# Will this change to a Trainium2 kernel pass its check?

The kernel runs 3 model parts in a row (ditxl, bertb, codegen350) on the 8 cores of one Trainium2 chip. It is written with Tile and Bass and kept as a source tree under src/, which a build step joins into one file. The check builds it, runs it in the instruction-level simulator with the race detector on, and compares the outputs with a reference. The source before the change passes.

## The change

~~~diff
--- a/src/bertb/ff.py
+++ b/src/bertb/ff.py
@@ -2,15 +2,15 @@
 from src.common.norm_t import Norm, affine, center, copies, mean_pe, scaled, variance
 from src.common.stream import RING
 from src.bertb import config as c
-UP, DOWN, STATS = (0, 3, 1), (4, 5), (6, 7)
+UP, DOWN, STATS = (4, 5, 6), (7, 0), (4, 5)
 PER = c.HC // 3
 def up(k):
     t, s, pe, act = k.t, k.s, k.pe, k.act
     pe.wait_ge(s.rows_u, 16)
     at = lambda q, i: k.bank(UP[q])[:, c.L * i : c.L * i + c.L]
     for q in range(3):
-        if q:
-            pe.wait_ge(s.up_act, 7 + q)
+        if q == 2:
+            pe.wait_ge(s.bo_dve, 5)
         for i in range(PER):
             m = PER * q + i
             pe.matmul(at(q, i), t.b_up[:], t.ident[: c.HC, m : m + 1].to_broadcast([c.HC, c.L]), start=i == 0, stop=False, skip_group_check=True)
@@ -31,11 +31,13 @@
 def residual(k):
     t, s, dve = k.t, k.s, k.dve
     dve.wait_ge(s.bo_dve, 12)
-    dve.tensor_tensor(t.b_x1b[:], t.b_x1[:], t.b_cols[:, c.B_DOWN : c.B_DOWN + 6].unsqueeze(2).to_broadcast([128, c.KC, c.L]), ALU.add).then_inc(s.bd_dve, 1)
+    dve.tensor_tensor(t.b_xb[:], t.b_x1[:], t.b_cols[:, c.B_DOWN : c.B_DOWN + 6].unsqueeze(2).to_broadcast([128, c.KC, c.L]), ALU.add).then_inc(s.bd_dve, 1)
 def down(k):
     t, s, pe, dve = k.t, k.s, k.pe, k.dve
     for q in range(3):
         pe.wait_ge(s.bu_act, q + 1)
+        if q == 0:
+            pe.wait_ge(s.up_act, 10)
         for n in ((0, 1), (2,), (3,))[q]:
             n = c.WDN[n]
             pe.wait_ge(k.ring[n % RING], 16 * (n // RING + 1))
@@ -51,7 +53,7 @@
         dve.wait_ge(s.bd_pe, g + 1)
         f = slice(3 * g, 3 * g + 3)
         out = k.bank(DOWN[g])[:, : 3 * c.L].rearrange("p (f l) -> p f l", l=c.L)
-        dve.tensor_tensor(t.b_r[:, f, :], out, t.b_x1b[:, f, :], ALU.add).then_inc(s.bd_dve, 1)
+        dve.tensor_tensor(t.b_r[:, f, :], out, t.b_xb[:, f, :], ALU.add).then_inc(s.bd_dve, 1)
 def ln(k):
     t, s = k.t, k.s
     return Norm(t.b_r[:], t.b_rb[:], t.b_c[:], t.b_sq[:], t.b_rstd[:], t.b_t[:], t.eps5[:], c.D, STATS, (s.bd_pe, s.bd_dve, s.bd_act), {"pe": 2, "dve": 1, "act": 0})
--- a/src/bertb/heads.py
+++ b/src/bertb/heads.py
@@ -4,7 +4,7 @@
 from src.ditxl.config import NT as N
 BASE = dict(pe=4 * N + 4, max=2 * N, row=4, exp=2 * N, pv=2, mix=4)
 O_BANKS = (6, 7)
-def run(k, between):
+def run(k, between, *fillers):
     t, s, pe = k.t, k.s, k.pe
     a = attn.Heads(c.NT, c.E, c.AUG, c.SCALE, qkv.BANKS, O_BANKS, (t.b_qT0, t.b_qT1), (t.b_kT0, t.b_kT1), t.b_vA, t.b_pT, t.b_nmax, t.b_rec, t.b_mix, BASE)
     pe.wait_ge(s.bq_act, 2)
@@ -16,5 +16,5 @@
         attn.s_tile(k, a, 0, i), attn.maximum(k, a, 0, i)
     between()
     attn.row(k, a, 0, 0)
-    attn.second_half(k, a)
+    attn.second_half(k, a, *fillers)
 
--- a/src/bertb/plan.py
+++ b/src/bertb/plan.py
@@ -18,7 +18,7 @@
 def over_wo(at):
     return run(at, ("b_wdn1", DN, BF, "upc", "bdn"), ("b_wdn2", DN, BF, "upc", "bdn"), ("b_out", [L, D], BF, "bout", "bout"))
 def over_up(at):
-    return run(at, ("b_hid", [128, HC, L], BF, "bup", "bdn"), ("b_x1b", [128, KC, L], F32, "bup", "bdn"))
+    return run(at, ("b_hid", [128, HC, L], BF, "bup", "bdn"))
 def acts(at):
     ch = [128, KC, L]
     return run(
@@ -28,7 +28,7 @@
         ("b_vT", [128, T], BF, "bqkv", "bqkv"), ("b_vA", [128, NT, 2, E + 1], BF, "upc", "battn"),
         ("b_nmax", [128, 2 * NT], BF, "battn", "battn"), ("b_rec", [128, NT, 1], F32, "battn", "battn"),
         ("b_mix", [128, NT, 128], BF, "battn", "battn"), ("b_mr", [L, 8, 128], BF, "upc", "boproj"), ("b_mT", ch, BF, "boproj", "boproj"),
-        ("b_xb", ch, F32, "bqkv", "boproj"), ("b_r", ch, F32, "boproj", "bdn"), ("b_rb", ch, BF, "boproj", "bdn"), ("b_c", ch, BF, "boproj", "bdn"),
+        ("b_xb", ch, F32, "bqkv", "bdn"), ("b_r", ch, F32, "boproj", "bdn"), ("b_rb", ch, BF, "boproj", "bdn"), ("b_c", ch, BF, "boproj", "bdn"),
         ("b_sq", ch, BF, "boproj", "bdn"), ("b_rstd", [128, L], F32, "boproj", "bdn"), ("b_t", ch, BF, "boproj", "bdn"),
         ("b_x1", ch, BF, "boproj", "bdn"), ("b_y", ch, BF, "bdn", "bout"),
     )
--- a/src/codegen350/qkv.py
+++ b/src/codegen350/qkv.py
@@ -2,7 +2,7 @@
 from src.common.kernel import ALU
 from src.common.norm_t import Norm, affine, center, mean_pe, scaled, variance
 from src.codegen350 import config as c
-BANKS = {"q": 0, "k": 4, "v": 5, "qr": 1, "kr": 2}
+BANKS = {"q": 4, "k": 6, "v": 7, "qr": 0, "kr": 6}
 STATS = (6, 7)
 def hand_over(k):
     k.pool.wait_ge(k.s.bd_dve, 11)
--- a/src/codegen350/rot.py
+++ b/src/codegen350/rot.py
@@ -40,6 +40,7 @@
     for i in range(4):
         h, r = i // 2, i % 2
         dve.tensor_copy(t.c_rot4[:, i, 64 * r : 64 * r + 64], t.c_rot[:, 64 * h : 64 * h + 64]).then_inc(s.cr_dve, 1)
-    dve.memset(t.c_p[:], 0.0).then_inc(s.cr_dve, 1)
-COLUMNS, ROT = 19, 28
+def zeros(k):
+    k.dve.memset(k.t.c_p[:], 0.0).then_inc(k.s.cr_dve, 1)
+COLUMNS, ROT = 19, 27
 
--- a/src/ditxl/down.py
+++ b/src/ditxl/down.py
@@ -24,11 +24,10 @@
         mm.then_inc(s.dn_pe, 1)
         dve.wait_ge(s.dn_pe, 9 * u + m + 1)
         dve.tensor_copy(t.d_part[:, :, m, :], ps.rearrange("p (s l) -> p s l", s=8)).then_inc(s.dn_dve, 1)
-        if m % 3 == 2:
-            p = m // 3
-            k.pool.wait_ge(s.dn_dve, 9 * u + m + 1)
-            f = slice(m - 2, m + 1)
-            exchange.scatter(k, (t.d_pr0, t.d_pr1)[u][:, :, f, :], t.d_part[:, :, f, :], getattr(s, f"x_ff_{u}{p}"), "R p S m l -> S p R m l", s.sent_ff)
+def send(k, u, p):
+    t, s, f = k.t, k.s, slice(3 * p, 3 * p + 3)
+    k.pool.wait_ge(s.dn_dve, 9 * u + 3 * p + 3)
+    exchange.scatter(k, (t.d_pr0, t.d_pr1)[u][:, :, f, :], t.d_part[:, :, f, :], getattr(s, f"x_ff_{u}{p}"), "R p S m l -> S p R m l", s.sent_ff)
 def residual(k, u):
     t, dve = k.t, k.dve
     dve.tensor_tensor(t.d_r[:, u], t.d_r[:, u], t.d_mbd[:].unsqueeze(2).to_broadcast([128, c.KC, c.L]), ALU.add).then_inc(k.s.rd_dve, 1)
--- a/src/ditxl/out.py
+++ b/src/ditxl/out.py
@@ -1,7 +1,7 @@
 from src.common import exchange
 from src.common.kernel import BF
 from src.ditxl import config as c
-BANKS = ((0, 4), (1, 2))
+BANKS = ((4, 5), (1, 2))
 def rows(k, u):
     t, s, pe, act = k.t, k.s, k.pe, k.act
     pe.wait_ge(s.rd_dve, 10 * u + 10)
--- a/src/schedule.py
+++ b/src/schedule.py
@@ -35,7 +35,6 @@
     mod.second_total(k, 4)
     own.own_rows(k, 4)
     bqkv.columns(k, 4)
-    warm(k, 6, 4)
     oproj.project(k, 0), oproj.ln2_start(k, 0), oproj.ln2_end(k, 0), oproj.send_h2(k, 0)
     oproj.project(k, 1)
     up.up(k, 0)
@@ -46,75 +45,70 @@
     up.up(k, 2)
     bqkv.fixed(k)
     down.residual(k, 0)
-    down.down(k, 0, 0, 6)
-    down.down(k, 0, 6, 9)
+    down.down(k, 0, 0, 3), down.send(k, 0, 0)
+    down.down(k, 0, 3, 6), down.send(k, 0, 1)
+    down.down(k, 0, 6, 7)
     down.total(k, 0, 0), bqkv.hand_over(k, 0)
+    down.down(k, 0, 7, 8)
     down.total(k, 0, 1), bqkv.hand_over(k, 1)
+    down.down(k, 0, 8, 9), down.send(k, 0, 2)
+    rot.ranks(k), rot.masks(k), rot.rotation(k, 3)
     for m in range(2):
         up.late(k, m, m + 1), up.gelu(k, 1, m, m + 1)
     k.act.preload_act_table_set("natural_log_exp_and_others")
+    k.pe.wait_ge(k.s.cr_dve, rot.COLUMNS)
 def bertb(k):
     bqkv.products(k), bqkv.empty(k)
-    bheads.run(k, lambda: (down.total(k, 0, 2), boproj.residual(k)))
+    bheads.run(k, lambda: (down.total(k, 0, 2), boproj.residual(k)), lambda: up.late(k, 2, 3, 0, 3), lambda: up.late(k, 2, 3, 3, 6), lambda: up.late(k, 2, 3, 6))
     boproj.send_mix(k, 8)
-    up.late(k, 2, 3)
-    k.pe.wait_ge(k.s.up_act, 6)
-    up.late(k, 3, 1)
     k.pe.wait_ge(k.s.at_mix, 8)
-    keys.turns(k, 0, (0, 4, 5))
+    k.pe.wait_ge(k.s.up_act, 7)
+    keys.turns(k, 0, (6, 7, 2))
+    boproj.project(k)
     keys.turned(k, k.pe, 3)
-    boproj.project(k)
-    k.pe.wait_ge(k.s.up_act, 7)
-    up.late(k, 4, 2, 0, 4)
+    up.late(k, 3, 1, 0, 4)
     boproj.ln_start(k)
-    up.late(k, 4, 2, 4)
+    up.late(k, 3, 1, 4)
     boproj.ln_end(k)
-    warm(k, 0, 6)
-    rot.ranks(k), rot.masks(k)
+    up.late(k, 4, 0)
     k.act.preload_act_table(ACT.Gelu_apprx_tanh)
-    up.gelu(k, 1, 2, 3), up.gelu(k, 1, 3, 1), up.gelu(k, 1, 4, 2)
+    up.gelu(k, 1, 2, 3), up.gelu(k, 1, 3, 1), up.gelu(k, 1, 4, 0)
     ff.up(k), ff.residual(k)
     k.act.preload_act_table_set("natural_log_exp_and_others")
-    k.pe.wait_ge(k.s.up_act, 10)
+    ff.down(k)
     down.down(k, 1, 0, 1)
-    k.pe.wait_ge(k.s.bu_act, 2)
+    ff.ln_start(k)
     down.down(k, 1, 1, 2)
-    ff.down(k)
-    ff.ln_start(k)
-    warm(k, 0, 2)
-    ff.ln_end(k)
+    ff.ln_end(k), rot.zeros(k)
     cqkv.hand_over(k)
     k.pool.wait_ge(k.s.x_hand_c, exchange.RECV)
-    k.pe.wait_ge(k.s.dn_dve, 11)
-    keys.turns(k, 3, (0, 3))
-    keys.turned(k, k.pe, 5)
+    down.down(k, 1, 2, 3), down.send(k, 1, 0)
+    keys.turns(k, 3, (6, 7, 0))
+    down.down(k, 1, 3, 5)
+    k.pe.wait_ge(k.s.bd_act, 4)
     out.rows(k, 0)
-    down.down(k, 1, 2, 7)
-    rot.rotation(k, 5)
-    k.pe.wait_ge(k.s.bd_act, 5)
-    k.pe.wait_ge(k.s.ro_act, 1)
-    keys.turns(k, 5, (6, 7, 0))
-    k.pe.wait_ge(k.s.cr_dve, rot.COLUMNS)
-    bout.rows(k, 5)
-    keys.turned(k, k.pe, 8)
+    keys.turned(k, k.pe, 6)
     down.residual(k, 1)
 def codegen350(k):
     cqkv.ln_start(k)
-    down.down(k, 1, 7, 8)
+    down.down(k, 1, 5, 6), down.send(k, 1, 1)
     cqkv.ln_end(k)
     k.pe.wait_ge(k.s.cl_act, 2)
-    k.pe.wait_ge(k.s.dn_dve, 16)
-    keys.turns(k, 8, (6, 7, 2))
-    down.down(k, 1, 8, 9)
-    k.pe.wait_ge(k.s.br_act, 1)
-    k.pe.wait_ge(k.s.cr_dve, rot.ROT)
+    k.pe.wait_ge(k.s.dn_dve, 15)
+    keys.turns(k, 6, (6, 7, 2))
     k.pe.wait_ge(k.s.ro_act, 2)
-    keys.turned(k, k.pe, 11)
-    k.pe.wait_ge(k.s.dn_dve, 18)
+    keys.turned(k, k.pe, 8)
     cqkv.products(k)
-    keys.turns(k, 11, (6,))
+    keys.turns(k, 9, (5, 1, 3))
+    keys.turned(k, k.pe, 9)
+    down.down(k, 1, 6, 7)
+    k.pe.wait_ge(k.s.cq_act, 2)
+    bout.rows(k, 7)
+    keys.turned(k, k.pe, 12)
+    down.down(k, 1, 7, 9), down.send(k, 1, 2)
 def codegen350_scores(k):
     k.act.preload_act_table(ACT.Gelu_apprx_tanh)
+    k.pe.wait_ge(k.s.dn_dve, 17)
     cff.up(k, 0, 2)
     keys.turned(k, k.pe, 12)
     scores.scores(k)
~~~

## Review

The diff drops the tile b_x1b and makes ff.residual write b_xb, whose lifetime in src/bertb/plan.py grows from boproj to bdn. Which tiles lie beside b_xb in that plan, and until which phase does each neighbour live?

~~~text
$ cat -n src/bertb/plan.py | sed -n '1,60p'
1	from concourse import mybir
2	from src.common.arena import run
3	from src.bertb.config import D, E, FF, HC, KC, L, NT, ROWS, T
4	BF, F32 = mybir.dt.bfloat16, mybir.dt.float32
5	def columns(at):
6	    return run(at, ("b_rows", [ROWS, 128], BF, "load", "qkv"), ("b_cols", [128, ROWS], F32, "qkv", "cout"), ("b_up", [HC, 128], BF, "load", "bup"))
7	UP, DN = [128, KC, 768], [128, 6, D]
8	def first(at):
9	    return run(
10	        at,
11	        ("b_wqkv", [128, 3, KC, 128], BF, "load", "bqkv"), ("b_wo", [128, KC, D], BF, "load", "boproj"), ("b_pT", [128, 2, NT, T], BF, "battn", "battn"),
12	        ("b_wup0", UP, BF, "load", "bup"), ("b_wup1", UP, BF, "load", "bup"),
13	    )
14	def ff(at):
15	    return run(at, ("b_wup2", UP, BF, "oproj", "bup"), ("b_wup3", UP, BF, "oproj", "bup"), ("b_wdn0", DN, BF, "oproj", "bdn"))
16	def over_round0(at):
17	    return run(at, ("b_wdn3", DN, BF, "bqkv", "bdn"))
18	def over_wo(at):
19	    return run(at, ("b_wdn1", DN, BF, "upc", "bdn"), ("b_wdn2", DN, BF, "upc", "bdn"), ("b_out", [L, D], BF, "bout", "bout"))
20	def over_up(at):
21	    return run(at, ("b_hid", [128, HC, L], BF, "bup", "bdn"), ("b_x1b", [128, KC, L], F32, "bup", "bdn"))
22	def acts(at):
23	    ch = [128, KC, L]
24	    return run(
25	        at,
26	        ("b_xa", [128, 8, KC, L], BF, "upc", "bqkv"),
27	        *((f"b_{n}{h}", [128, T], BF, "upc", "battn") for n in ("qT", "kT") for h in range(2)),
28	        ("b_vT", [128, T], BF, "bqkv", "bqkv"), ("b_vA", [128, NT, 2, E + 1], BF, "upc", "battn"),
29	        ("b_nmax", [128, 2 * NT], BF, "battn", "battn"), ("b_rec", [128, NT, 1], F32, "battn", "battn"),
30	        ("b_mix", [128, NT, 128], BF, "battn", "battn"), ("b_mr", [L, 8, 128], BF, "upc", "boproj"), ("b_mT", ch, BF, "boproj", "boproj"),
31	        ("b_xb", ch, F32, "bqkv", "boproj"), ("b_r", ch, F32, "boproj", "bdn"), ("b_rb", ch, BF, "boproj", "bdn"), ("b_c", ch, BF, "boproj", "bdn"),
32	        ("b_sq", ch, BF, "boproj", "bdn"), ("b_rstd", [128, L], F32, "boproj", "bdn"), ("b_t", ch, BF, "boproj", "bdn"),
33	        ("b_x1", ch, BF, "boproj", "bdn"), ("b_y", ch, BF, "bdn", "bout"),
34	    )
~~~

It showed that run() lists b_xb inside acts at line 31 and b_hid and b_x1b in over_up at line 21; the addresses are not there. Following acts and over_up from these lines: where does src/plan.py place them?

~~~text
$ cat -n src/plan.py | sed -n '1,70p'
1	from concourse import mybir
2	from src.common.arena import BASE, END, run
3	from src.bertb import plan as b
4	from src.codegen350 import plan as c
5	from src.ditxl import plan as d
6	BF, F32 = mybir.dt.bfloat16, mybir.dt.float32
7	f, z = "load", "cout"
8	CONST, at = run(
9	    0,
10	    ("ident", [128, 128], BF, f, z), ("ones", [128, 128], BF, f, z), ("ident_f", [128, 128], F32, f, z), ("eps6", [128, 1], F32, f, z), ("eps5", [128, 1], F32, f, z),
11	)
12	D_COLS, at = d.columns(at)
13	B_COLS, at = b.columns(at)
14	C_CONSTS, EARLY_AT = c.consts(at)
15	EARLY, MIDDLE_AT = d.early(EARLY_AT)
16	D_FF, b_ff_at = d.ff(EARLY_AT)
17	B_FF, k0_at = b.ff(b_ff_at)
18	K0, k0_end = c.key(k0_at, 0, "oproj")
19	B_ROUND0, round0_end = b.over_round0(EARLY_AT)
20	C_RECEIVED, received_end = c.received(round0_end)
21	C_WO, _ = c.wo(EARLY_AT)
22	C_WEIGHTS, weights_end = c.weights(b_ff_at)
23	MIDDLE, ROWS_AT = d.middle(MIDDLE_AT)
24	ff_at = MIDDLE_AT + 20736
25	B_OVER_WO, over_wo_end = b.over_wo(MIDDLE_AT)
26	V012, _ = c.values(MIDDLE_AT, 0, 1, 2)
27	V3, _ = c.values(b_ff_at + 18432, 3)
28	C_VALUES = C_RECEIVED + V012 + V3 + C_WO
29	B_OVER_UP, k1_at = b.over_up(ff_at)
30	K1, k1_end = c.key(k1_at, 1, "bup")
31	ROWS, FIRST_AT = d.rows(ROWS_AT)
32	B_ACTS, acts_end = b.acts(ROWS_AT)
33	B_FIRST, k2_at = b.first(FIRST_AT)
34	C_WQKV, _ = c.wqkv(FIRST_AT)
35	C_ACTS, c_acts_end = c.acts(FIRST_AT + 13824)
36	K2, k3_at = c.key(k2_at, 2, "load")
37	K3, end = c.key(k3_at, 3, "load")
38	PLAN = CONST + D_COLS + B_COLS + C_CONSTS + EARLY + D_FF + B_FF + C_VALUES + C_WEIGHTS + MIDDLE + B_ROUND0 + B_OVER_WO + B_OVER_UP
39	PLAN += C_WQKV + ROWS + B_ACTS + B_FIRST + C_ACTS + K0 + K1 + K2 + K3
40	FREE = END - BASE - end
41	assert received_end <= EARLY_AT + 2 * 6912 and k0_end <= MIDDLE_AT and weights_end <= k0_at and over_wo_end <= ff_at and k1_end <= ff_at + 10368
42	assert c_acts_end <= k2_at and acts_end <= FIRST_AT, (c_acts_end - k2_at, acts_end - FIRST_AT)
43	assert FREE >= 0, FREE
44	LOADED = {"late_f": {"c_wdn", "c_wo"}, "late_v": {"c_v0", "c_v1", "c_v2", "c_v3"}}
45	LATE = LOADED["late_f"] | LOADED["late_v"]
46	NEW = {"c_nmax", "c_mrow", "c_ps", "c_dd", "c_u", "c_mix", "c_part"}
47	SUM = {"c_part", "c_pr", "c_blk", "c_y", "ident"}
48	NOT_FIRST = {"c_sb", "c_hid"}
49	FIRST = {n for n, *_ in PLAN} - LATE - NEW - NOT_FIRST - SUM | {"ident"}
50	SCORES = NOT_FIRST | {"c_k0", "c_k1", "c_k2", "c_k3", "c_qbd", "c_hT", "c_wup", "c_nm", "b_cols", "ident", "d_pr1", "d_mod", "d_r", "d_y", "d_out"}
51	SECOND = NEW | LATE | {"c_sb", "c_nm", "c_p", "c_xm", "c_z", "c_v", "c_hid", "c_hrow", "c_fr", "c_bdn", "ones", "ident"}
~~~

Line 30 of src/plan.py puts K1 at k1_at, the end of over_up, so c_k1 slides down by the bytes of b_x1b over memory at ff_at inside MIDDLE. Following d.middle from line 23: which tiles of src/ditxl/plan.py lie from MIDDLE_AT+20736 on, and until which phase, now that c_k1 starts lower?

~~~text
$ cat -n src/ditxl/plan.py | sed -n '1,60p'
1	from concourse import mybir
2	from src.common.arena import run
3	from src.ditxl.config import D, E, KC, L, M1, M2, NT, ROWS, T
4	BF, F32 = mybir.dt.bfloat16, mybir.dt.float32
5	def columns(at):
6	    col = [128, KC]
7	    return run(
8	        at,
9	        ("d_rows", [ROWS, 128], BF, "load", "ln1"), ("d_cols", [128, ROWS], F32, "ln1", "cattn"), ("d_bm", [128, M2], F32, "ln1", "attn"),
10	        ("d_rows1", [M1, 128], BF, "load", "ln1"), ("d_b1", [128, M1], F32, "ln1", "ln1"), ("d_cond", [2, 128], BF, "load", "ln1"), ("d_cc", [128, 2], F32, "ln1", "ln1"),
11	        ("d_th", [128, 2], F32, "ln1", "ln1"), ("d_half", [128, 2], F32, "ln1", "ln1"), ("d_silu", [128, 2], BF, "ln1", "attn"),
12	        ("d_m1", [128, M1], F32, "ln1", "ln1"), ("d_m1r", [M1, 128], F32, "ln1", "ln1"),
13	        ("d_sh1", col, F32, "ln1", "qkv"), ("d_sc1", col, F32, "ln1", "qkv"),
14	        ("d_m2", [128, M2], F32, "qkv", "attn"), ("d_m2r", [M2, 128], F32, "qkv", "attn"),
15	        ("d_mod", [128, 4, KC], F32, "attn", "cattn"), ("d_mbo", col, F32, "attn", "oproj"), ("d_mbd", col, F32, "attn", "cattn"),
16	        ("d_st", [128, NT, 3, 6], F32, "ln1", "ln1"), ("d_mv", [128, NT, 2], F32, "ln1", "ln1"), ("d_rs", [128, NT], F32, "ln1", "ln1"),
17	        ("d_nmax", [128, 2 * NT], BF, "attn", "attn"), ("d_rec", [128, NT, 1], F32, "attn", "attn"),
18	    )
19	def early(at):
20	    x, at = run(at, ("d_x", [128, NT, D], BF, "load", "ln1"), ("d_xh", [128, 3, D], BF, "ln1", "ln1"))
21	    p, _ = run(x[0][3], ("d_pT", [128, 2, NT, T], BF, "attn", "attn"))
22	    qk, _ = run(x[0][3], ("d_qk", [128, NT, 288], BF, "qkv", "qkv"))
23	    xt, at = run(at, ("d_xT", [128, KC, T], BF, "ln1", "ln1"), ("d_wm1", [128, 128 * M1], BF, "load", "ln1"), ("d_wm1b", [16, 128 * M1], BF, "load", "ln1"))
24	    w, _ = run(xt[0][3], ("d_wm2", [128, 128 * M2], BF, "qkv", "attn"), ("d_wm2b", [16, 128 * M2], BF, "qkv", "attn"))
25	    rest, at = run(
26	        at,
27	        ("d_hT", [128, KC, T], BF, "ln1", "qkv"), ("d_wqkv", [128, 3, KC, 144], BF, "load", "qkv"),
28	        *((f"d_{n}T{h}", [128, T], BF, "load", "attn") for n in "qk" for h in range(2)), ("d_vA", [128, NT, 2, E + 1], BF, "load", "attn"),
29	    )
30	    return x + p + qk + xt + w + rest, at
31	def middle(at):
32	    return run(at, ("d_wo", [128, KC, D], BF, "load", "oproj"), ("d_wup", [128, KC, 576], BF, "load", "boproj"), ("d_wdn", [128, 5, D], BF, "load", "cqkv"))
33	def rows(at):
34	    ch, f = [128, 2, KC, L], "oproj"
35	    first, mid = run(
36	        at,
37	        ("d_mix", [128, NT, 144], BF, "attn", "attn"), ("d_mr", [L, 2, 8, 144], BF, "load", f), ("d_xo", [2 * L, D], BF, "load", f),
38	        ("d_xb", ch, F32, "attn", f), ("d_mT", ch, BF, f, f), ("d_rb", ch, BF, f, f), ("d_c", ch, BF, f, f),
39	        ("d_sq", ch, BF, f, f), ("d_rstd", [128, 2, L], F32, f, f), ("d_t", ch, BF, f, f),
40	    )
41	    blocks, _ = run(mid, ("d_m1a", [M1, 8, 128], F32, "load", "ln1"), ("d_m2a", [M2, 8, 128], F32, "load", "attn"))
42	    last, end = run(
43	        mid,
44	        ("d_h2", ch, BF, f, "upn"), ("d_out", [L, 2, D], BF, "upn", "cattn"), ("d_r", ch, F32, f, "cattn"), ("d_y", ch, BF, "dnc", "cattn"),
45	    )
46	    return first + blocks + last, end
47	def ff(at):
48	    every = [128, 8, KC, L]
49	    return run(
50	        at,
51	        ("d_h2a0", every, BF, "oproj", "upn"), ("d_pr0", every, BF, "oproj", "upn"), ("d_h2a1", every, BF, "oproj", "boproj"),
52	        ("d_hid", [128, 5, 384], BF, "upc", "cqkv"), ("d_part", every, BF, "dnc", "cattn"), ("d_pr1", every, BF, "oproj", "cattn"),
53	    )
~~~

It showed d_wup following d_wo at lines 32, ending at boproj, while b_hid and c_k1 start at bup. Sizes need config values. From the K1 move: who loads c_k1, and where do b_xb, b_hid, d_wup, and the semaphores bo_dve and up_act occur?

~~~text
$ grep -rnE 'c_k1|c_k\{|late_v|b_xb\b|b_x1b|b_hid|d_wup|bo_dve|up_act|^(D|KC|L|T|HC|NT|PT|E) ?=|^D, |bd_act|bd_dve|cr_dve|ro_act' src
src/ditxl/down.py:22:                pe.wait_ge(s.up_act, 5 * u + j + 1)
src/ditxl/down.py:41:        pe.wait_ge(s.up_act, 5)
src/ditxl/config.py:1:D, T, E, FF = 1152, 768, 72, 4608
src/ditxl/config.py:2:KC = 9
src/ditxl/config.py:3:NT = 6
src/ditxl/config.py:8:L = 48
src/ditxl/plan.py:32:    return run(at, ("d_wo", [128, KC, D], BF, "load", "oproj"), ("d_wup", [128, KC, 576], BF, "load", "boproj"), ("d_wdn", [128, 5, D], BF, "load", "cqkv"))
src/ditxl/up.py:13:            last = pe.matmul(k.bank(BANKS[m])[:n, :384], t.d_wup[:, j, 128 * m : 128 * m + n], t.d_h2a0[:, :, j, :], start=j == 0, stop=j == c.KC - 1)
src/ditxl/up.py:22:    act.activation(t.d_hid[:n, m, :], k.bank(bank)[:n, :384], ACT.Gelu_apprx_tanh, bias=t.d_cols[:n, c.B_UP + m : c.B_UP + m + 1]).then_inc(s.up_act, 1)
src/ditxl/up.py:30:        last = pe.matmul(k.bank(bank)[:n, :384], t.d_wup[:, j, 128 * m : 128 * m + n], t.d_h2a1[:, :, j, :], start=j == 0, stop=j == c.KC - 1)
src/ditxl/load.py:48:    issue(k, c.WUP, [(t.d_wup[:], kp(g("w_up"))), (t.d_wdn[:, :4, :], kp(wdn[0:512, :])), (t.d_wdn[:64, 4, :], wdn[512:576, :])])
src/ditxl/out.py:14:        act.copy(t.d_out[:, u, 128 * f0 : 128 * (f0 + n)], ps[:, : 128 * n]).then_inc(s.ro_act, 1)
src/ditxl/out.py:15:    k.pool.wait_ge(s.ro_act, 2 * u + 2)
src/schedule.py:61:    k.pe.wait_ge(k.s.up_act, 6)
src/schedule.py:67:    k.pe.wait_ge(k.s.up_act, 7)
src/schedule.py:78:    k.pe.wait_ge(k.s.up_act, 10)
src/schedule.py:94:    k.pe.wait_ge(k.s.bd_act, 5)
src/schedule.py:95:    k.pe.wait_ge(k.s.ro_act, 1)
src/schedule.py:97:    k.pe.wait_ge(k.s.cr_dve, rot.COLUMNS)
src/schedule.py:110:    k.pe.wait_ge(k.s.cr_dve, rot.ROT)
src/schedule.py:111:    k.pe.wait_ge(k.s.ro_act, 2)
src/schedule.py:132:    k.pe.wait_ge(k.s.ro_act, 4)
src/common/sems.py:3:    "su_pool su_fix enda got0 end1 got1 end end2 late_q late_u late_f late_v sent sent_h2 sent_ff sent0 own0 sent1 "
src/common/sems.py:9:    "op_pe op_dve op_act x_h2_00 x_h2_01 x_h2_02 x_h2_10 x_h2_11 x_h2_12 up_pe up_act dn_pe dn_dve x_ff_00 x_ff_01 "
src/common/sems.py:10:    "x_ff_02 x_ff_10 x_ff_11 x_ff_12 rd_pe rd_dve ro_pe ro_act x_y0_0 x_y0_1"
src/common/sems.py:13:    "rows_b rows_u bc_pe bc_dve bf_dve x_hand0 x_hand1 bq_pe bq_act bq_dve x_bmix bo_pe bo_dve bo_act bu_pe bu_act "
src/common/sems.py:14:    "bd_pe bd_dve bd_act br_pe br_act x_y1_0"
src/common/sems.py:17:    "rows_c cr_pe cr_dve ck_pe ck_act ck_dve x_hand_c cl_pe cl_dve cl_act cq_pe cq_dve cq_act cs_pe cs_dve cs_act "
src/plan.py:44:LOADED = {"late_f": {"c_wdn", "c_wo"}, "late_v": {"c_v0", "c_v1", "c_v2", "c_v3"}}
src/plan.py:45:LATE = LOADED["late_f"] | LOADED["late_v"]
src/plan.py:50:SCORES = NOT_FIRST | {"c_k0", "c_k1", "c_k2", "c_k3", "c_qbd", "c_hT", "c_wup", "c_nm", "b_cols", "ident", "d_pr1", "d_mod", "d_r", "d_y", "d_out"}
src/stream_order.py:37:    wait(s.late_v, 64)
src/bertb/ff.py:13:            pe.wait_ge(s.up_act, 7 + q)
src/bertb/ff.py:26:                    pe.wait_ge(s.bo_dve, 7 + j)
src/bertb/ff.py:30:        act.activation(t.b_hid[:, PER * q : PER * q + PER, :], k.bank(UP[q])[:, : PER * c.L].rearrange("p (m l) -> p m l", l=c.L), ACT.Gelu_apprx_tanh).then_inc(s.bu_act, 1)
src/bertb/ff.py:33:    dve.wait_ge(s.bo_dve, 12)
src/bertb/ff.py:34:    dve.tensor_tensor(t.b_x1b[:], t.b_x1[:], t.b_cols[:, c.B_DOWN : c.B_DOWN + 6].unsqueeze(2).to_broadcast([128, c.KC, c.L]), ALU.add).then_inc(s.bd_dve, 1)
src/bertb/ff.py:46:                last = pe.matmul(out, w[:, j % 6, 128 * f : 128 * f + 128], t.b_hid[:, j, :], start=j == 0 and f % 3 == 0, stop=j == c.HC - 1, skip_group_check=True)
src/bertb/ff.py:49:    dve.wait_ge(s.bd_dve, 1)
src/bertb/ff.py:54:        dve.tensor_tensor(t.b_r[:, f, :], out, t.b_x1b[:, f, :], ALU.add).then_inc(s.bd_dve, 1)
(75 lines in all)
~~~

It gave ditxl D=1152 and KC=9, so d_wup spans 9*576*2 = 10368 bytes from ff_at; it did not show a c_k1 loader but pointed to stream_order.py with wait() entries. From K1's move: when does the stream load c_k1, and on which counts of up or bd semaphores does it wait?

~~~text
$ cat -n src/stream_order.py | sed -n '1,70p'
1	from src.bertb import load as b
2	from src.codegen350 import load as g
3	from src.common.exchange import RECV
4	from src.ditxl import load as d
5	def stream(k):
6	    s, wait = k.s, k.sp.wait_ge
7	    d.first(k)
8	    d.rows(k)
9	    d.second(k)
10	    b.rows(k)
11	    b.first(k)
12	    g.rows(k)
13	    g.keys(k, 2)
14	    wait(s.x_mix0, RECV)
15	    b.up(k, 0), b.up(k, 1)
16	    wait(s.at_pv, 2)
17	    wait(s.x_h2_02, RECV)
18	    b.up(k, 2)
19	    wait(s.x_hand1, RECV)
20	    wait(s.op_pe, 10)
21	    b.up(k, 3), b.down(k, 0), b.down(k, 1)
22	    wait(s.x_bmix, RECV)
23	    b.down(k, 2)
24	    wait(s.rd_pe, 3)
25	    b.down(k, 3), g.keys(k, 3), g.keys(k, 0)
26	    wait(s.bo_pe, 3)
27	    g.qkv(k)
28	    wait(s.up_pe, 10)
29	    g.keys(k, 1)
30	    wait(s.bd_pe, 2)
31	    g.values(k, 0)
32	    wait(s.x_hand_c, RECV)
33	    g.ff(k, 0)
34	    for i in range(1, 4):
35	        g.values(k, i)
36	    g.ff(k, 1), g.out(k)
37	    wait(s.late_v, 64)
~~~

Lines 28-29 of stream_order.py wait for up_pe 10 before keys 1, so loading c_k1 over d_wup follows ten up groups. Still open: banks, the removed ROT wait, early rot.masks tiles. Which lines of src/codegen350 name the rotation tiles, their counts and their waits?

~~~text
$ grep -rnE 'cr_dve|cr_pe|cr_act|c_rot|"c_p"|c_rk|c_mask|rows_c|c_cols|ROT\b|COLUMNS|def rotation|def masks|def ranks|def consts|def acts' src/codegen350
src/codegen350/plan.py:6:def consts(at):
src/codegen350/plan.py:10:        ("c_rot", [128, 128], BF, f, z), ("c_rot4", [128, 4, 128], BF, f, z), ("c_swap", [128, 64, 2], BF, f, z), ("c_row", [1, 2, 128], F32, f, z), ("c_cs", [1, 2, 16], BF, f, z),
src/codegen350/plan.py:26:def acts(at):
src/codegen350/plan.py:34:        ("c_nmax", [B, 2], BF, "cattn", "cattn"), ("c_mrow", [1, 2, B], BF, "cattn", "cattn"), ("c_p", [128, 4, B], BF, f, "cattn"),
src/codegen350/load.py:6:        sp.dma_start(dst, src).then_inc(k.s.rows_c, 16)
src/codegen350/rot.py:2:def ranks(k):
src/codegen350/rot.py:6:        dve.memset(t.c_first[:], one).then_inc(s.cr_dve, 1)
src/codegen350/rot.py:7:        dve.memset(t.c_fr[:], one).then_inc(s.cr_dve, 1)
src/codegen350/rot.py:8:def masks(k):
src/codegen350/rot.py:11:        (t.c_rot4[:], 0.0), (t.c_row[:, 0, :], 1.0), (t.c_row[:, 1, :], 0.0), (t.c_one[:], 1.0), (t.c_hrow[:, 0, 0:64], 1.0), (t.c_hrow[:, 1, 64:128], 1.0),
src/codegen350/rot.py:14:        dve.memset(out, value).then_inc(s.cr_dve, 1)
src/codegen350/rot.py:15:def rotation(k, bank):
src/codegen350/rot.py:17:    dve.wait_ge(s.rows_c, 48)
src/codegen350/rot.py:18:    dve.wait_ge(s.cr_dve, 10)
src/codegen350/rot.py:22:            dve.tensor_copy(t.c_row[:, 0, at], t.c_cs[:, 0, :]).then_inc(s.cr_dve, 1)
src/codegen350/rot.py:23:            dve.tensor_scalar(t.c_row[:, 1, at], t.c_cs[:, 1, :], -1.0 if odd else 1.0, None, ALU.mult).then_inc(s.cr_dve, 1)
src/codegen350/rot.py:24:    pe.wait_ge(s.cr_dve, 18)
src/codegen350/rot.py:28:    last.then_inc(s.cr_pe, 1)
src/codegen350/rot.py:30:    dve.wait_ge(s.cr_pe, 1)
src/codegen350/rot.py:31:    dve.tensor_copy(t.c_csc[:], ps).then_inc(s.cr_dve, 1)
src/codegen350/rot.py:32:    dve.tensor_copy(t.c_swap[:, :, 0], pairs[:, :, 1]).then_inc(s.cr_dve, 1)
src/codegen350/rot.py:33:    dve.tensor_copy(t.c_swap[:, :, 1], pairs[:, :, 0]).then_inc(s.cr_dve, 1)
src/codegen350/rot.py:34:    dve.wait_ge(s.cr_dve, 21)
src/codegen350/rot.py:35:    dve.tensor_scalar(t.c_swap[:], t.c_swap[:], t.c_csc[:, 1:2], None, ALU.mult).then_inc(s.cr_dve, 1)
src/codegen350/rot.py:36:    dve.wait_ge(s.cr_dve, 22)
src/codegen350/rot.py:38:    dve.scalar_tensor_tensor(t.c_rot[:], t.ident[:], t.c_csc[:, 0:1], swapped, ALU.mult, ALU.add).then_inc(s.cr_dve, 1)
src/codegen350/rot.py:39:    dve.wait_ge(s.cr_dve, 23)
src/codegen350/rot.py:42:        dve.tensor_copy(t.c_rot4[:, i, 64 * r : 64 * r + 64], t.c_rot[:, 64 * h : 64 * h + 64]).then_inc(s.cr_dve, 1)
src/codegen350/rot.py:43:    dve.memset(t.c_p[:], 0.0).then_inc(s.cr_dve, 1)
src/codegen350/rot.py:44:COLUMNS, ROT = 19, 28
src/codegen350/qkv.py:46:        last = pe.matmul(qr[:, i, :], t.c_rot4[:, i, :], t.c_q[:], start=True, stop=True)
src/codegen350/qkv.py:54:        last = pe.matmul(kr[:, h, :], t.c_rot4[:, 2 * h, :], t.c_k[:], start=True, stop=True)
~~~

ROT is only defined within codegen350, and c_rot4 is read by qkv.py lines 46 and 54; whether another wait orders that is open. Masks and rotation now run earlier, before bertb. From the tile names c_row, c_hrow, c_fr, c_p: do any lie in c.acts over FIRST_AT bytes still live as b_wqkv, b_wo or b_pT?

~~~text
$ cat -n src/codegen350/plan.py | sed -n '1,50p'
1	from concourse import mybir
2	from src.common.arena import run
3	from src.codegen350.config import B, D, KC, PIECE, XC
4	BF, F32 = mybir.dt.bfloat16, mybir.dt.float32
5	CACHE = [128, PIECE, 128]
6	def consts(at):
7	    f, z = "load", "cout"
8	    return run(
9	        at,
10	        ("c_rot", [128, 128], BF, f, z), ("c_rot4", [128, 4, 128], BF, f, z), ("c_swap", [128, 64, 2], BF, f, z), ("c_row", [1, 2, 128], F32, f, z), ("c_cs", [1, 2, 16], BF, f, z),
11	        ("c_one", [1, 1], F32, f, z), ("c_csc", [128, 2], F32, f, z), ("c_hrow", [1, 2, 128], BF, f, z),
12	        ("c_first", [128, 1], F32, f, z), ("c_fr", [1, B], BF, f, z), ("c_bdn", [1, D], BF, f, z),
13	    )
14	def key(at, i, first):
15	    return run(at, (f"c_k{i}", CACHE, BF, first, "cattn"))
16	def received(at):
17	    return run(at, ("c_ya", [128, 8, XC, 48], BF, "boproj", "cqkv"))
18	def values(at, *pieces):
19	    return run(at, *((f"c_v{i}", CACHE, BF, "bout", "cattn") for i in pieces))
20	def wo(at):
21	    return run(at, ("c_wo", [128, 2, D], BF, "bout", "cout"))
22	def wqkv(at):
23	    return run(at, ("c_wqkv", [128, 3, KC, 128], BF, "bup", "cqkv"))
24	def weights(at):
25	    return run(at, ("c_wup", [128, KC, 512], BF, "bdn", "cattn"), ("c_wdn", [128, 4, D], BF, "bdn", "cout"))
26	def acts(at):
27	    f, x, h = "bdn", [128, XC, B], [128, B]
28	    return run(
29	        at,
30	        ("c_x", x, BF, "bout", "cout"), ("c_c", x, BF, "cqkv", "cqkv"), ("c_sq", x, BF, "cqkv", "cqkv"), ("c_rstd", h, F32, "cqkv", "cqkv"),
31	        ("c_t", x, BF, "cqkv", "cqkv"), ("c_hT", [128, KC, B], BF, "cqkv", "cattn"),
32	        ("c_q", h, BF, "cqkv", "cattn"), ("c_k", h, BF, "cqkv", "cattn"), ("c_v", [64, 2, B], BF, "cqkv", "cattn"), ("c_qbd", [128, 4, B], BF, "cqkv", "cattn"),
33	        ("c_z", [64, 2, B], BF, "cqkv", "cattn"), ("c_sb", [128, 2, B], BF, "cattn", "cattn"), ("c_nm", [B, 2], F32, "cattn", "cattn"),
34	        ("c_nmax", [B, 2], BF, "cattn", "cattn"), ("c_mrow", [1, 2, B], BF, "cattn", "cattn"), ("c_p", [128, 4, B], BF, f, "cattn"),
35	        ("c_ps", [128, 2, B], F32, "cattn", "cattn"), ("c_dd", [128, 2, B], F32, "cattn", "cattn"), ("c_u", [64, 2, B], F32, "cattn", "cattn"), ("c_mix", [128, 2, B], BF, "cattn", "cout"),
36	        ("c_hid", [128, 4, B], BF, "cattn", "cout"), ("c_xm", x, BF, "cqkv", "cout"), ("c_part", [B, D], BF, "cout", "cout"),
37	        ("c_pr", [B, 8, 128], BF, "cqkv", "cout"), ("c_blk", [B, 128], BF, "cout", "cout"), ("c_y", [B, 8, 128], BF, "cqkv", "cout"),
38	    )
~~~

Those rotation tiles lie in consts from load to cout, and c_p starts at bdn, so early masks share no bytes there. Still open: banks given to ff, out, cqkv, keys and heads fillers. Following BANKS, UP, DOWN and STATS of the diff: which bank numbers do the ditxl and bertb stages use?

~~~text
$ grep -rnE 'BANKS? = |BANK = |STATS = |bank\([0-9]|"[a-z]+": [0-9]|O_BANKS\b.*=|def (up|late|gelu|turns|turned|warm|down|total)\(|up\.late|fillers|BANKS = \(|\bbo_dve, [0-9]|bo_act, [0-9]|bd_act, [0-9]' src
src/ditxl/down.py:5:BANKS = ((0, 4, 5), (2, 3, 1))
src/ditxl/down.py:6:SUM_BANKS = ((6, 7, 6), (1, 2, 1))
src/ditxl/down.py:7:def down(k, u, first, last_chunk):
src/ditxl/down.py:35:def total(k, u, p):
src/ditxl/mod.py:45:def total(k, bank, n, every, sem, dve_at):
src/ditxl/up.py:5:BANKS = (1, 2, 3, 6, 7)
src/ditxl/up.py:6:def up(k, p):
src/ditxl/up.py:19:def gelu(k, u, m, bank):
src/ditxl/up.py:23:def late(k, m, bank, first=0, last_chunk=c.KC):
src/ditxl/qkv.py:4:TILE_BANK = (6, 7, 0, 1, 2, 3)
src/ditxl/qkv.py:5:V_BANK = (4, 5)
src/ditxl/qkv.py:6:TURN_BANK = ((6, 0), (2, 6))
src/ditxl/out.py:4:BANKS = ((0, 4), (1, 2))
src/ditxl/ln1.py:16:    slot, xh = k.bank(3 * (j % 2), 3), t.d_xh[:, j % 3, :]
src/ditxl/ln1.py:22:    slot = k.bank(3 * (j % 2), 3)[:, : 128 * c.KC].rearrange("p (f n) -> p f n", n=128)
src/ditxl/oproj.py:9:STATS = ((6, 7), (5, 0))
src/schedule.py:54:        up.late(k, m, m + 1), up.gelu(k, 1, m, m + 1)
src/schedule.py:60:    up.late(k, 2, 3)
src/schedule.py:62:    up.late(k, 3, 1)
src/schedule.py:68:    up.late(k, 4, 2, 0, 4)
src/schedule.py:70:    up.late(k, 4, 2, 4)
src/schedule.py:94:    k.pe.wait_ge(k.s.bd_act, 5)
src/common/warm.py:1:def warm(k, bank, n):
src/common/arena.py:4:BANK = 512
src/common/arena.py:5:BANKS = 8
src/bertb/ff.py:5:UP, DOWN, STATS = (0, 3, 1), (4, 5), (6, 7)
src/bertb/ff.py:7:def up(k):
src/bertb/ff.py:26:                    pe.wait_ge(s.bo_dve, 7 + j)
src/bertb/ff.py:33:    dve.wait_ge(s.bo_dve, 12)
src/bertb/ff.py:35:def down(k):
src/bertb/ff.py:57:    return Norm(t.b_r[:], t.b_rb[:], t.b_c[:], t.b_sq[:], t.b_rstd[:], t.b_t[:], t.eps5[:], c.D, STATS, (s.bd_pe, s.bd_dve, s.bd_act), {"pe": 2, "dve": 1, "act": 0})
src/bertb/load.py:27:def up(k, i):
src/bertb/load.py:29:def down(k, i):
src/bertb/qkv.py:6:BANKS = (0, 4, 5)
src/bertb/heads.py:6:O_BANKS = (6, 7)
src/bertb/oproj.py:6:TURN, GROUP, STATS = 0, (4, 5), (6, 7)
src/bertb/oproj.py:11:    dve.tensor_tensor(t.b_xb[:], t.d_y[:, 0, : c.KC, :], t.b_cols[:, c.B_O : c.B_O + 6].unsqueeze(2).to_broadcast([128, c.KC, c.L]), ALU.add).then_inc(s.bo_dve, 1)
src/bertb/oproj.py:23:    dve.tensor_tensor(t.b_mT[:], ps, t.b_cols[:, c.B_V : c.B_V + 6].unsqueeze(2).to_broadcast([128, c.KC, c.L]), ALU.add).then_inc(s.bo_dve, 1)
src/bertb/oproj.py:25:    pe.wait_ge(s.bo_dve, 2)
src/bertb/oproj.py:35:        dve.tensor_tensor(t.b_r[:, f, :], out.rearrange("p (f l) -> p f l", l=c.L), t.b_xb[:, f, :], ALU.add).then_inc(s.bo_dve, 1)
(48 lines in all)
~~~

Banks came out: down for u=1 uses 2, 3, 1, SUM_BANKS for u=1 is 1, 2, 1, bertb oproj TURN 0, GROUP 4, 5, STATS 6, 7. The dn_dve wait shrinks to 17, leaving chunk 8's bank 1. Which waits on dn_dve guard down and total?

~~~text
$ grep -rnE 'fill|dn_dve|SUM_BANKS|BANKS\[u|down\.total|cff\.|scores\.|total_|between' src
src/ditxl/down.py:6:SUM_BANKS = ((6, 7, 6), (1, 2, 1))
src/ditxl/down.py:18:            pe.wait_ge(s.dn_dve, 9 * u + m - 2)
src/ditxl/down.py:19:        ps = k.bank(BANKS[u][m % 3])[:, :384]
src/ditxl/down.py:26:        dve.tensor_copy(t.d_part[:, :, m, :], ps.rearrange("p (s l) -> p s l", s=8)).then_inc(s.dn_dve, 1)
src/ditxl/down.py:29:            k.pool.wait_ge(s.dn_dve, 9 * u + m + 1)
src/ditxl/down.py:37:    ps = k.bank(SUM_BANKS[u][p])[:, : 3 * c.L]
src/ditxl/down.py:43:        pe.wait_ge(s.dn_dve, 18)
src/ditxl/out.py:8:    for i, (b, f0, n) in enumerate(((BANKS[u][0], 0, 5), (BANKS[u][1], 5, 4))):
src/schedule.py:51:    down.total(k, 0, 0), bqkv.hand_over(k, 0)
src/schedule.py:52:    down.total(k, 0, 1), bqkv.hand_over(k, 1)
src/schedule.py:58:    bheads.run(k, lambda: (down.total(k, 0, 2), boproj.residual(k)))
src/schedule.py:88:    k.pe.wait_ge(k.s.dn_dve, 11)
src/schedule.py:106:    k.pe.wait_ge(k.s.dn_dve, 16)
src/schedule.py:113:    k.pe.wait_ge(k.s.dn_dve, 18)
src/schedule.py:118:    cff.up(k, 0, 2)
src/schedule.py:120:    scores.scores(k)
src/schedule.py:121:    cff.up(k, 2, 4), cff.gelu(k)
src/schedule.py:125:        down.total(k, 1, p)
src/schedule.py:128:    scores.maximum(k)
src/schedule.py:129:    scores.exps(k)
src/schedule.py:130:    cff.share_start(k)
src/schedule.py:131:    cff.share_down(k, 0)
src/schedule.py:133:    scores.values(k)
src/schedule.py:134:    cff.share_down(k, 1)
src/schedule.py:135:    cff.share(k)
src/schedule.py:173:        cff.finish(k)
src/common/setup.py:8:    pool.affine_select(out=t.ident[:], in_=t.ident[:], pattern=[[-1, 128]], compare_op=ALU.not_equal, fill=1.0, base=0, channel_multiplier=1).then_inc(s.su_pool, 1)
src/common/sems.py:9:    "op_pe op_dve op_act x_h2_00 x_h2_01 x_h2_02 x_h2_10 x_h2_11 x_h2_12 up_pe up_act dn_pe dn_dve x_ff_00 x_ff_01 "
src/bertb/qkv.py:36:    pe.wait_ge(s.dn_dve, 9)
src/bertb/heads.py:7:def run(k, between):
src/bertb/heads.py:17:    between()
~~~

down.py line 43 waits for dn_dve 18, which likely guards total on bank 1; line 18 guards reuse of a bank after three chunks. The fillers were not shown by name in second_half. From the cqkv.BANKS and shortened wait: which banks does cqkv write, and after which waits?

~~~text
$ grep -rnE 'bank\(|BANKS?\b|pe\.wait_ge|^def |act\.(copy|activation)|cq_dve' src/codegen350/qkv.py
5:BANKS = {"q": 0, "k": 4, "v": 5, "qr": 1, "kr": 2}
7:def hand_over(k):
10:def ln(k):
14:def ln_start(k):
19:    k.pe.wait_ge(s.cl_dve, 2)
21:def ln_end(k):
26:def products(k):
29:        ps = k.bank(BANKS[n])[:, : c.B]
31:            pe.wait_ge(s.late_q, 48)
34:                pe.wait_ge(s.cl_dve, 5 + j)
39:        act.copy(t.c_v[:, h, :], k.bank(BANKS["v"])[64 * h : 64 * h + 64, : c.B]).then_inc(s.cq_act, 1)
40:    qr = k.bank(BANKS["qr"])[:, : 4 * c.B].rearrange("p (i b) -> p i b", i=4)
41:    kr = k.bank(BANKS["kr"])[:, : 2 * c.B].rearrange("p (h b) -> p h b", h=2)
43:    dve.tensor_copy(t.c_q[:], k.bank(BANKS["q"])[:, : c.B]).then_inc(s.cq_dve, 1)
44:    pe.wait_ge(s.cq_dve, 1)
49:    dve.tensor_copy(t.c_k[:], k.bank(BANKS["k"])[:, : c.B]).then_inc(s.cq_dve, 1)
51:    dve.tensor_copy(t.c_qbd[:], qr).then_inc(s.cq_dve, 1)
52:    pe.wait_ge(s.cq_dve, 2)
57:    dve.wait_ge(s.cq_dve, 3)
59:    dve.tensor_mul(t.c_z[:], own, kr[:64]).then_inc(s.cq_dve, 1)
~~~

Lines 44 and 52 of codegen350 qkv.py order the copies of q and k before qr and kr, so kr may reuse bank 6; line 39's two cq_act counts release v's bank. Following cff.up and scores after dn_dve 17: which banks do ff and scores there write, after which waits?

~~~text
$ grep -rnE 'bank\([^B]|BANKS?\[[^"]|pe\.wait_ge\(s\.(c[sfkp]|a|u)|pe\.wait_ge\(k|^[A-Z][A-Z_, ]* = [({0-9]|def (up|scores|maximum|turns|turned|project)|wait_ge\((k\.)?s\.(cq|ck)_' src/codegen350
src/codegen350/ff.py:4:HID, SHARE, SUM = 3, (4, 5), 6
src/codegen350/ff.py:5:def up(k, first, last_chunk):
src/codegen350/ff.py:7:    ps = k.bank(HID)[:, : 4 * c.B].rearrange("p (m b) -> p m b", m=4)
src/codegen350/ff.py:17:    ps = k.bank(HID)[:, : 4 * c.B].rearrange("p (m b) -> p m b", m=4)
src/codegen350/ff.py:25:        o, at = k.bank(SHARE[a])[: c.B, :], slice(512 * a, 512 * a + 512)
src/codegen350/ff.py:30:    o, at = k.bank(SHARE[a])[: c.B, :], slice(512 * a, 512 * a + 512)
src/codegen350/ff.py:31:    k.pe.wait_ge(k.s.cf_act, 4)
src/codegen350/ff.py:36:    pe.wait_ge(s.cs_dve, 10)
src/codegen350/ff.py:38:        o, at = k.bank(SHARE[a])[: c.B, :], slice(512 * a, 512 * a + 512)
src/codegen350/ff.py:43:    act.copy(t.c_part[:, :512], k.bank(SHARE[0])[: c.B, :]).then_inc(s.cf_act, 1)
src/codegen350/ff.py:45:    dve.tensor_copy(t.c_part[:, 512:], k.bank(SHARE[1])[: c.B, :]).then_inc(s.cf_dve, 1)
src/codegen350/ff.py:51:    ps = k.bank(SUM)[: c.B, :128]
src/codegen350/config.py:1:D, B, E = 1024, 96, 64
src/codegen350/config.py:2:KC, XC = 8, 6
src/codegen350/config.py:4:SCALE = 0.125
src/codegen350/config.py:5:EPS = 1e-5
src/codegen350/config.py:6:PIECE = 24
src/codegen350/config.py:7:GROUP = 8
src/codegen350/config.py:8:KEYS = (34, 35, 24, 33)
src/codegen350/scores.py:4:S, TURN, SELF, ROW, SP, DEN, OUT = 0, 4, 5, 6, 7, 1, 2
src/codegen350/scores.py:6:    return k.bank(bank)[:, : 4 * c.B].rearrange("p (i b) -> p i b", i=4)
src/codegen350/scores.py:7:def scores(k):
src/codegen350/scores.py:10:    pe.wait_ge(s.cq_dve, 3)
src/codegen350/scores.py:18:def maximum(k):
src/codegen350/scores.py:20:    tp = k.bank(TURN, dt=BF)[: c.B, :256].rearrange("b (r n) -> b r n", r=2)
src/codegen350/scores.py:21:    own = k.bank(SELF)[: c.B, :2]
src/codegen350/scores.py:22:    pe.wait_ge(s.cs_dve, 2)
src/codegen350/scores.py:23:    pe.wait_ge(s.cq_dve, 4)
src/codegen350/scores.py:24:    pe.wait_ge(s.cq_act, 2)
src/codegen350/scores.py:34:    row = k.bank(ROW)[0:1, : 2 * c.B].rearrange("p (h b) -> p h b", h=2)
src/codegen350/scores.py:35:    pe.wait_ge(s.cs_dve, 4)
src/codegen350/scores.py:43:    ps, sp = four(k, S), k.bank(SP)[:, : 2 * c.B]
src/codegen350/scores.py:45:    pe.wait_ge(s.cs_dve, 5)
src/codegen350/scores.py:57:    den = k.bank(DEN)[:, : 2 * c.B].rearrange("p (h b) -> p h b", h=2)
src/codegen350/scores.py:60:    pe.wait_ge(s.cs_act, 2)
src/codegen350/scores.py:75:    dve.wait_ge(s.cq_act, 2)
src/codegen350/load.py:12:COUNTS = {"late_f": 48, "late_v": 64}
src/codegen350/rot.py:25:    ps = k.bank(bank)[:, 0:2]
src/codegen350/rot.py:44:COLUMNS, ROT = 19, 28
src/codegen350/qkv.py:5:BANKS = {"q": 0, "k": 4, "v": 5, "qr": 1, "kr": 2}
(58 lines in all)
~~~

HID is bank 3, S is 0, SP is 7: dn_dve 17 frees bank 3 and cq_dve 3 bank 0, but bank 7 follows bout.rows, and the br_act wait is gone. Still from the diff: who counts br_act and bd_act, and how does second_half take fillers?

~~~text
$ grep -rnE 'second_half|br_act|ACT\.(Ln|Exp|Sqrt|Square|Rsqrt)|x_ff_\{|x_ff_1|"act"|RECV =|n\.act|\bact\.(activation|copy|mul)\(.*(rstd|rb|sq)|\]\(\)$|^\s+[a-z]+\(\)$|bd_act|def (center|variance|scaled|mean_pe|copies|affine|rows)\(' src
src/ditxl/down.py:31:            exchange.scatter(k, (t.d_pr0, t.d_pr1)[u][:, :, f, :], t.d_part[:, :, f, :], getattr(s, f"x_ff_{u}{p}"), "R p S m l -> S p R m l", s.sent_ff)
src/ditxl/down.py:39:    pe.wait_ge(getattr(s, f"x_ff_{u}{p}"), exchange.RECV)
src/ditxl/stats.py:19:    act.activation(out, t.d_mv[:, 2 * p : 2 * p + 2, 1], ACT.Ln, bias=t.eps6[:]).then_inc(s.sd_act, 1)
src/ditxl/stats.py:21:    act.activation(out, out, ACT.Exp, scale=-0.5).then_inc(s.sd_act, 1)
src/ditxl/plan.py:33:def rows(at):
src/ditxl/mod.py:37:def rows(k, ps, n, mine, out, pe_at, dve_at):
src/ditxl/load.py:17:def rows(k):
src/ditxl/heads.py:32:    attn.second_half(
src/ditxl/out.py:5:def rows(k, u):
src/ditxl/ln1.py:29:    first()
src/ditxl/ln1.py:43:            total()
src/ditxl/oproj.py:45:    base = {"pe": PE * u + 4, "dve": DVE * u + 1, "act": ACT * u}
src/schedule.py:94:    k.pe.wait_ge(k.s.bd_act, 5)
src/schedule.py:109:    k.pe.wait_ge(k.s.br_act, 1)
src/common/norm_t.py:8:def copies(k, m, groups):
src/common/norm_t.py:12:        k.act.copy(m.rb[:, n * g : n * g + n, :], m.r[:, n * g : n * g + n, :]).then_inc(m.act, 1)
src/common/norm_t.py:13:def mean_pe(k, m, groups):
src/common/norm_t.py:18:            k.pe.wait_ge(m.act, m.base["act"] + i // n + 1)
src/common/norm_t.py:21:def center(k, m, groups):
src/common/norm_t.py:28:    k.act.activation(m.sq, m.c, ACT.Square, scale=float(m.width) ** -0.5).then_inc(m.act, 1)
src/common/norm_t.py:29:def variance(k, m, groups):
src/common/norm_t.py:31:    k.pe.wait_ge(m.act, m.base["act"] + groups + 1)
src/common/norm_t.py:36:    k.act.activation(m.rstd, ps, ACT.Ln, bias=m.eps).then_inc(m.act, 1)
src/common/norm_t.py:37:    k.act.wait_ge(m.act, m.base["act"] + groups + 2)
src/common/norm_t.py:38:    k.act.activation(m.rstd, m.rstd, ACT.Exp, scale=-0.5).then_inc(m.act, 1)
src/common/norm_t.py:39:def scaled(k, m, groups):
src/common/norm_t.py:40:    k.dve.wait_ge(m.act, m.base["act"] + groups + 3)
src/common/norm_t.py:42:def affine(k, m, groups, out, gain, bias, of=None):
src/common/attn.py:80:    act.activation(a.pT[:, h, i, :], slot(k, a, r)[:, : 128 * n], ACT.Exp, scale=a.scale).then_inc(s.at_exp, 1)
src/common/attn.py:99:def second_half(k, a, first=None, second=None, third=None):
src/common/attn.py:109:            first()
src/common/attn.py:111:            second()
src/common/attn.py:115:        third()
src/common/exchange.py:2:RECV = 16
src/common/sems.py:10:    "x_ff_02 x_ff_10 x_ff_11 x_ff_12 rd_pe rd_dve ro_pe ro_act x_y0_0 x_y0_1"
src/common/sems.py:14:    "bd_pe bd_dve bd_act br_pe br_act x_y1_0"
src/build.py:206:    main()
src/bertb/ff.py:57:    return Norm(t.b_r[:], t.b_rb[:], t.b_c[:], t.b_sq[:], t.b_rstd[:], t.b_t[:], t.eps5[:], c.D, STATS, (s.bd_pe, s.bd_dve, s.bd_act), {"pe": 2, "dve": 1, "act": 0})
src/bertb/load.py:4:def rows(k):
src/bertb/heads.py:17:    between()
(51 lines in all)
~~~

second_half takes first, second and third, so three fillers fit; norm_t lines 12 to 38 count copies, Square, Ln and Exp, so with two groups bd_act 4 is Ln, the bank 5 reader. Of br_act, the lines shown were schedule.py 109 and the name list at sems.py 14. The question for the check: does anything order bout.rows' bank 7 read before scores' SP write?

## Verdict

1. The change moves banks, splits sends, hoists rotation, delays bout.rows and puts the residual in b_xb. 2. b_x1b lay in d_wup's bytes (over_up starts at ff_at), while up.late reads d_wup. b_xb lies in acts; bertb/oproj.py 35 reads it with bo_dve counts, and ff.py 33 waits for bo_dve 12. c_k1 moves lower, but stream_order.py 28 waits for up_pe 10. 3. Rotation's bank 3 is released by COLUMNS 19, the c_csc copy, before the fillers; attn.py 99 accepts three. 4. ff.up gets bertb/oproj.py's GROUP banks 4, 5 and mean bank 6 (bo_dve 5, likely the centering). ff.down's bank 0 waits for up_act 10. With two groups, bd_act 4 is Ln, the reader of bank 5, so out.rows likely may follow. 5. In cqkv, kr reuses bank 6 after cq_dve 2, and cq_act 2 frees v's bank 7. dn_dve 17 frees HID bank 3; down.py 43 waits for dn_dve 18 before bank 1 likely sums. 6. Open: c_rot4 lost its ROT wait; the later DVE copy behind cq_dve 1 orders it if DVE completes in order, which was not read. 7. Heaviest, open: bank 7, from bout.rows to SP, lost br_act 1. Likely Pool waits for br_act before send(1, 2), whose x_ff_12 total awaits ahead of exps. 8. Weighed together, the likely outcome is a pass.

Forecast: passes.

## The check

~~~text
tile_stack_ditxl_bertb_codegen350.py: 43 modules, 1853 lines
Relative error of output 0 in the simulator: 2.491e-03
Relative error of output 1 in the simulator: 5.698e-03
Relative error of output 2 in the simulator: 7.306e-03
1 passed
~~~

## What the pass rests on

The check passed with relative errors 2.491e-03, 5.698e-03 and 7.306e-03, but did not show which order covered bank 7. The diff puts up.late(4, 0) after boproj.ln_end, while ff.residual waits for bo_dve 12 alone. This run restores b_x1b over d_wup and asks whether the choice of b_xb carries the safety.

The choice of b_xb keeps ff.residual's DVE write outside d_wup. With b_x1b back in over_up, its 1152 bytes start 2304 bytes past ff_at, inside the 10368 bytes of d_wup. In the changed schedule PE issues up.late(4, 0) after boproj.ln_end, and it reads d_wup. The residual waits for bo_dve 12, which follows the norm and likely does not cover those later matmuls, so a DVE write against a PE read of the same bytes should be reported as a data race.

~~~diff
--- a/src/bertb/ff.py
+++ b/src/bertb/ff.py
@@ -31,7 +31,7 @@
 def residual(k):
     t, s, dve = k.t, k.s, k.dve
     dve.wait_ge(s.bo_dve, 12)
-    dve.tensor_tensor(t.b_xb[:], t.b_x1[:], t.b_cols[:, c.B_DOWN : c.B_DOWN + 6].unsqueeze(2).to_broadcast([128, c.KC, c.L]), ALU.add).then_inc(s.bd_dve, 1)
+    dve.tensor_tensor(t.b_x1b[:], t.b_x1[:], t.b_cols[:, c.B_DOWN : c.B_DOWN + 6].unsqueeze(2).to_broadcast([128, c.KC, c.L]), ALU.add).then_inc(s.bd_dve, 1)
 def down(k):
     t, s, pe, dve = k.t, k.s, k.pe, k.dve
     for q in range(3):
@@ -53,7 +53,7 @@
         dve.wait_ge(s.bd_pe, g + 1)
         f = slice(3 * g, 3 * g + 3)
         out = k.bank(DOWN[g])[:, : 3 * c.L].rearrange("p (f l) -> p f l", l=c.L)
-        dve.tensor_tensor(t.b_r[:, f, :], out, t.b_xb[:, f, :], ALU.add).then_inc(s.bd_dve, 1)
+        dve.tensor_tensor(t.b_r[:, f, :], out, t.b_x1b[:, f, :], ALU.add).then_inc(s.bd_dve, 1)
 def ln(k):
     t, s = k.t, k.s
     return Norm(t.b_r[:], t.b_rb[:], t.b_c[:], t.b_sq[:], t.b_rstd[:], t.b_t[:], t.eps5[:], c.D, STATS, (s.bd_pe, s.bd_dve, s.bd_act), {"pe": 2, "dve": 1, "act": 0})
--- a/src/bertb/plan.py
+++ b/src/bertb/plan.py
@@ -18,7 +18,7 @@
 def over_wo(at):
     return run(at, ("b_wdn1", DN, BF, "upc", "bdn"), ("b_wdn2", DN, BF, "upc", "bdn"), ("b_out", [L, D], BF, "bout", "bout"))
 def over_up(at):
-    return run(at, ("b_hid", [128, HC, L], BF, "bup", "bdn"))
+    return run(at, ("b_hid", [128, HC, L], BF, "bup", "bdn"), ("b_x1b", [128, KC, L], F32, "bup", "bdn"))
 def acts(at):
     ch = [128, KC, L]
     return run(
~~~

The build likely succeeds, and the simulator likely stops with RaceCondition between the DVE write of b_x1b in src/bertb/ff.py line 34 and the d_wup read by up.late in src/ditxl/up.py line 30.

~~~text
tile_stack_ditxl_bertb_codegen350.py: 43 modules, 1853 lines
E   concourse.bass_interp.WorkerRaceCondition: Worker process crashed during simulation: 1 (exit code 1), 2 (exit code 1), 3 (exit code 1), 4 (exit code 1), 5 (exit code 1), 6 (exit code 1), 7 (exit code 1), 8 (exit code 1)
E   Worker 1 raised bass_rust.RaceCondition: Single-core race (core 0)
E   WRITE(timed_kernel/b_x1b_178) without proper synchronization with prior op READ(timed_kernel/d_wup_171) which is PE instruction #981, but this WRITE is only synchronized with PE instructions through #978.
E   Prior Instruction I-3625 :  PE Matmult out=[dt.float32@banks_set:[[4096, 64], [1, 384]]] in=[dt.bfloat16@timed_kernel/d_h2a1_155_set+96:[[3456, 128], [432, 8], [1, 48]], dt.bfloat16@timed_kernel/d_wup_171_set+1664:[[5184, 128], [1, 64]]] start_tensor_calc=False stop_tensor_calc=False tile_size=(128, 64) tile_position=(0, 0)  layer=timed_kernel
E   Current Instruction I-3826 : DVE TensorTensor wait:S[bo_dve]>=12 out=[dt.float32@timed_kernel/b_x1b_178_set:[[288, 128], [1, 288]]] in=[dt.bfloat16@timed_kernel/b_x1_215_set:[[288, 128], [1, 288]], dt.float32@timed_kernel/b_cols_124_set+24:[[74, 128], [1, 6], [0, 48]]] op=AluOpType.add  update:S[bd_dve]++1 layer=timed_kernel
E   Prior READ AP: PhysicalAccessPattern(ap=[[5184, 128], [1, 64]], offset=1664, dtype=dt.bfloat16, dynamic_ap_info=None, memref='timed_kernel/d_wup_171', memsetref='timed_kernel/d_wup_171_set', shape_register=None, bass_ap=None)
E   Current WRITE AP: PhysicalAccessPattern(ap=[[288, 128], [1, 288]], offset=0, dtype=dt.float32, dynamic_ap_info=None, memref='timed_kernel/b_x1b_178', memsetref='timed_kernel/b_x1b_178_set', shape_register=None, bass_ap=None)
E   Shadow view of prior READ:1161
E   Shadow view of current WRITE:1831
E   Prior Instruction Traceback:
E     File "test_sim_stack_ditxl_bertb_codegen350.py", line 1161, in test_tile_stack_ditxl_bertb_codegen350
E       _rtest()
E     File "test_sim_stack_ditxl_bertb_codegen350.py", line 867, in test_tile_stack_ditxl_bertb_codegen350
E       _ret = tile_stack_ditxl_bertb_codegen350_kernel(tc, ins, outs)
E     File "src/main.py:27, in tile_stack_ditxl_bertb_codegen350_kernel
E       schedule__program(k)
E     File "src/schedule.py:147, in schedule__program
E       schedule__bertb(k)
E     File "src/schedule.py:73, in schedule__bertb
E       ditxl_up__late(k, 4, 0)
E     File "src/ditxl/up.py:30, in ditxl_up__late
E       last = pe.matmul(k.bank(bank)[:n, :384], t.d_wup[:, j, 128 * m : 128 * m + n], t.d_h2a1[:, :, j, :], start=j == 0, stop=j == ditxl_config__KC - 1)
E   Current Instruction Traceback:
E     File "test_sim_stack_ditxl_bertb_codegen350.py", line 1161, in test_tile_stack_ditxl_bertb_codegen350
E       _rtest()
E     File "test_sim_stack_ditxl_bertb_codegen350.py", line 867, in test_tile_stack_ditxl_bertb_codegen350
E       _ret = tile_stack_ditxl_bertb_codegen350_kernel(tc, ins, outs)
E     File "src/main.py:27, in tile_stack_ditxl_bertb_codegen350_kernel
E       schedule__program(k)
E     File "src/schedule.py:147, in schedule__program
E       schedule__bertb(k)
E     File "src/schedule.py:76, in schedule__bertb
E       bertb_ff__up(k), bertb_ff__residual(k)
E     File "src/bertb/ff.py:34, in bertb_ff__residual
E       dve.tensor_tensor(t.b_x1b[:], t.b_x1[:], t.b_cols[:, bertb_config__B_DOWN : bertb_config__B_DOWN + 6].unsqueeze(2).to_broadcast([128, bertb_config__KC, bertb_config__L]), common_kernel__ALU.add).then_inc(s.bd_dve, 1)
E   caused by RuntimeError: in instruction I-3826: OpDebugInfo(OpDebugInfoData { op_name: None, tensorizer_id: None, filename: Some("tile_stack_ditxl_bertb_codegen350.py"), lineno: Some(414), bass_funcname: Some("bertb_ff__residual"), kernel_name: Some("test_tile_stack_ditxl_bertb_codegen350:timed_kernel"), 
E   (The other workers' errors are in this exception's `raised`, and on stderr.)
1 failed
~~~

## Why

The change moves the last up.late behind boproj.ln_end in src/schedule.py, while ff.residual on DVE still waits for bo_dve 12. It passes with the residual in b_xb, which src/plan.py places in acts, after MIDDLE and so outside d_wup. With b_x1b back in over_up, inside d_wup's bytes, the run ended in RaceCondition: the DVE write was synchronized with PE only through #978, and the d_wup read by up.late(4, 0) was #981. The runs do not isolate what covers bank 7 without the br_act wait, or c_rot4 without the ROT wait.

The residual write over d_wup's bytes held in the source before the change, with the last up.late issued before boproj.ln_end, and failed with it issued after; in that later order, the write to b_xb held.

Read before the verdict: src/bertb/plan.py:1-60, src/plan.py:1-70, src/ditxl/plan.py:1-60, src/stream_order.py:1-70, src/codegen350/plan.py:1-50.
